# Will this change to a Trainium2 kernel pass its check?

The kernel runs 3 model parts in a row (electra, cnx2, lstm) on the 8 cores of one Trainium2 chip. It is written with Tile and Bass and kept as a source tree under src/, which a build step joins into one file. The check builds it, runs it in the instruction-level simulator with the race detector on, and compares the outputs with a reference. The source before the change passes.

## The change

~~~diff
--- a/src/cnx2/chain.py
+++ b/src/cnx2/chain.py
@@ -1,31 +1,40 @@
 from src.cnx2 import conv, fold, load, mlp, window
 from src.cnx2.config import PIECES
-from src.common.warm import warm
+from src.common.warm import pace
 from src.electra import emit as e_emit
 from src.electra.config import FIRST
 FILL = {
-    ("share", 0): ([("electra attend b", 3), ("cnx2 diagonals 1", 2)], 4),
-    ("sizes", 0): ([("electra emit a", 1), ("cnx2 diagonals 1", 1)], 4),
-    ("down", 0): ([("cnx2 diagonals 1", 3), ("electra b", 1)], 5),
-    ("share", 1): ([("electra b", 3)], 4),
+    ("share", 0): ([("electra attend b", 3), ("cnx2 diagonals 1", 2)], 3),
+    ("sizes", 0): ([("electra emit a", 1), ("cnx2 diagonals 1", 1)], 2),
+    ("down", 0): ([("cnx2 diagonals 1", 3), ("electra b", 1)], 3),
+    ("share", 1): ([("electra b", 3)], 3),
     ("sizes", 1): ([("electra b", 2)], 2),
-    ("down", 1): ([("electra b", 3)], 0),
+    ("down", 1): ([("electra b", 3)], 1),
 }
 def fill(env, stage, b):
-    work, dummies = FILL[stage, b]
+    work, ticks = FILL[stage, b]
     for name, quanta in work:
         env.side.go(name, quanta)
-    warm(env, dummies)
+    pace(env, ticks, 3)
+def convolve(env, b, ready=lambda p: None):
+    norm = conv.start(env, b)
+    ready(0)
+    for p, piece in enumerate(PIECES):
+        if p + 1 < len(PIECES):
+            ready(p + 1)
+        conv.conv(env, b, norm, piece)
+        if p:
+            norm.add(PIECES[p - 1])
+    norm.add(PIECES[-1])
+    return norm
 def run(env):
     env.side.add("electra emit a", e_emit.emit(env, FIRST))
-    norm = conv.start(env, 0)
-    for piece in PIECES:
-        conv.conv(env, 0, norm, piece)
+    norm = convolve(env, 0)
     for b in range(2):
         conv.share(env, b, norm)
         env.stream.advance(f"c_hall_{b}_2")
+        fill(env, "share", b)
         window.residual(env) if b == 0 else fold.residual(env)
-        fill(env, "share", b)
         mlp.up(env, b)
         env.stream.advance(f"c_sizes_{b}")
         fill(env, "sizes", b)
@@ -34,13 +43,12 @@
         env.stream.advance(f"c_got_{b}_2")
         if b == 0:
             load.prepare_bias(env, 1)
-            norm = conv.start(env, 1)
+            fill(env, "down", 0)
+            norm = convolve(env, 1, lambda p: fold.fold(env, 0, p))
         else:
             env.next_round()
-        fill(env, "down", b)
-        for p, piece in enumerate(PIECES):
-            fold.fold(env, b, p)
-            if b == 0:
-                conv.conv(env, 1, norm, piece)
+            fill(env, "down", 1)
+            for p in range(len(PIECES)):
+                fold.fold(env, 1, p)
     env.side.finish("electra emit a")
 
--- a/src/cnx2/conv.py
+++ b/src/cnx2/conv.py
@@ -12,7 +12,6 @@
             nc.tensor.matmul(u[:, i, :], lhsT=diag[:, c * TAPS + j, :], rhs=win[:, c, j : j + OWN], start=j == 0, stop=j == TAPS - 1)
     nc.vector.tensor_copy(norm.tile("ub")[:, at, :], u[:])
     nc.scalar.copy(norm.tile("u")[:, at, :], u[:])
-    norm.add(piece)
 def share(env, b, norm):
     h = env.tile(f"c_h_{b}")
     norm.normalize()
--- a/src/cnx2/fold.py
+++ b/src/cnx2/fold.py
@@ -1,4 +1,4 @@
-from src.cnx2.config import BANKS, HALO, OWN, PIECES
+from src.cnx2.config import BANKS, CT, HALO, OWN, PIECES
 from src.cnx2.load import chan
 from src.common.env import ALU
 from src.common.views import spread
@@ -12,9 +12,10 @@
     for i, c in enumerate(piece):
         nc.vector.scalar_tensor_tensor(out[:, c, :], ps[:, i, :], ls[:, c : c + 1], res[:, c, :], op0=ALU.mult, op1=ALU.add)
     if b == 0:
-        for i, c in enumerate(piece):
-            nc.vector.scalar_tensor_tensor(t("new")[:, c, :], ps[:, i, :], ls[:, c : c + 1], res[:, c, :], op0=ALU.mult, op1=ALU.add)
+        nc.scalar.copy(env.tile("c_new_0")[:, piece[0] : piece[-1] + 1, :], ps[:])
 def residual(env):
-    own = env.tile("c_new_0")[:, :, HALO : HALO + OWN]
-    env.nc.vector.tensor_tensor(env.tile("c_res_1")[:], own, spread(env.tile("c_bls")[:, :, 1], 2, OWN), ALU.add)
+    nc, new, ls, own = env.nc, env.tile("c_new_0"), chan(env, "ls0"), slice(HALO, HALO + OWN)
+    for c in range(CT):
+        nc.vector.scalar_tensor_tensor(new[:, c, own], new[:, c, own], ls[:, c : c + 1], env.tile("c_res_0")[:, c, own], op0=ALU.mult, op1=ALU.add)
+    nc.vector.tensor_tensor(env.tile("c_res_1")[:], new[:, :, own], spread(env.tile("c_bls")[:, :, 1], 2, OWN), ALU.add)
 
--- a/src/cnx2/plan.py
+++ b/src/cnx2/plan.py
@@ -17,7 +17,7 @@
         f"c_up_{b}": ([128, CT, MINE], BF16, "c_load", up),
         f"c_down_{b}": ([128, HT, C], BF16, "c_load", down),
         f"c_win_{b}": ([128, CT, WIN], BF16, first, up),
-        f"c_res_{b}": ([128, CT, win], F32, conv, fold),
+        f"c_res_{b}": ([128, CT, win], F32, conv, "c_up_1" if b == "0" else fold),
         f"c_h_{b}": ([128, CT, OWN], BF16, conv, up),
         f"c_mlp_{b}": ([128, HT, PADDED], BF16, "c_load" if b == "0" else up, down),
         f"c_junk_{b}": ([128, 384], BF16, up, up),
~~~

## Review

The diff moves norm.add out of conv.conv in src/cnx2/conv.py into a new convolve, which adds one piece later, and puts fold.fold calls between. Which tiles does conv.conv read and write per piece, which pool holds its PSUM tile, and what does conv.start prepare?

~~~text
$ cat -n src/cnx2/conv.py | sed -n '1,50p'
1	from src.cnx2.config import BANKS, EPS, OWN, PIECES, TAPS
2	from src.cnx2.load import chan
3	from src.common.norms import ColumnNorm
4	def start(env, b):
5	    return ColumnNorm(env, f"c_n_{b}", BANKS["sums"], chan(env, f"g_a{b}"), EPS)
6	def conv(env, b, norm, piece):
7	    nc, win, diag = env.nc, env.tile(f"c_win_{b}"), env.tile(f"c_diag_{b}")
8	    at = slice(piece[0], piece[-1] + 1)
9	    u = env.arena.turn(BANKS["piece"], [128, len(piece), OWN], name="conv")
10	    for i, c in enumerate(piece):
11	        for j in range(TAPS):
12	            nc.tensor.matmul(u[:, i, :], lhsT=diag[:, c * TAPS + j, :], rhs=win[:, c, j : j + OWN], start=j == 0, stop=j == TAPS - 1)
13	    nc.vector.tensor_copy(norm.tile("ub")[:, at, :], u[:])
14	    nc.scalar.copy(norm.tile("u")[:, at, :], u[:])
15	    norm.add(piece)
16	def share(env, b, norm):
17	    h = env.tile(f"c_h_{b}")
18	    norm.normalize()
19	    for p, piece in enumerate(PIECES):
20	        at = slice(piece[0], piece[-1] + 1)
21	        norm.scaled(h[:, at, :], at)
22	        env.exchange.gather(env.tile(f"c_hall_{b}_{p}")[:], h[:, at, :], "R p k c -> S p R k c")
~~~

conv.conv takes its PSUM tile with arena.turn on BANKS piece, copies it to ub and u, then adds, and conv.start builds a ColumnNorm on BANKS sums from src/common/norms.py. What does ColumnNorm add read, when does its sums tile get allocated, and which start and stop flags depend on piece order?

~~~text
$ cat -n src/common/norms.py | sed -n '1,75p'
1	from dataclasses import dataclass
2	from typing import Any
3	from src.common.env import ALU, BF16, F32
4	from src.common.views import spread
5	from src.common.warm import warm
6	def power(env, out, in_, exponent):
7	    env.nc.gpsimd.tensor_tensor(out, in_, env.tile(exponent)[: in_.shape[0], :].broadcast_to(list(in_.shape)), ALU.pow)
8	def inverse_root(env, out, var, eps, scale=1.0):
9	    env.nc.vector.tensor_scalar(out, var, scale, eps, op0=ALU.mult, op1=ALU.add)
10	    power(env, out, out, "minus_half")
11	def norm_plan(name, tiles, n, first, last):
12	    shape = [128, tiles, n]
13	    return {
14	        f"{name}_u": (shape, F32, first, last),
15	        f"{name}_ub": (shape, BF16, first, last),
16	        f"{name}_c": (shape, F32, first, last),
17	        f"{name}_cg": (shape, F32, first, last),
18	        f"{name}_sq": (shape, BF16, first, last),
19	        f"{name}_small": ([n, 2], F32, first, last),
20	        f"{name}_split": ([n, 2], BF16, first, last),
21	    }
22	@dataclass
23	class ColumnNorm:
24	    env: Any
25	    name: str
26	    banks: tuple
27	    gain: Any
28	    eps: float
29	    mean: Any = None
30	    rstd: Any = None
31	    def tile(self, what):
32	        return self.env.tile(f"{self.name}_{what}")
33	    def add(self, tiles):
34	        nc, ub = self.env.nc, self.tile("ub")
35	        _, count, n = ub.shape
36	        for k in tiles:
37	            if k == 0:
38	                self.mean = self.env.arena.turn(self.banks, [128, n], name="mean")
39	            nc.tensor.matmul(self.mean[:], lhsT=self.env.tile("ones")[:], rhs=ub[:, k, :], start=k == 0, stop=k == count - 1)
40	    def normalize(self):
41	        env, nc, (u, c, cg, sq, small, split) = self.env, self.env.nc, map(self.tile, ("u", "c", "cg", "sq", "small", "split"))
42	        _, tiles, n = u.shape
43	        wide = 1.0 / (128 * tiles)
44	        warm(env, 2)
45	        nc.vector.scalar_tensor_tensor(c[:], spread(self.mean[:], 1, tiles), -wide, u[:], op0=ALU.mult, op1=ALU.add)
46	        nc.vector.tensor_tensor(sq[:], c[:], c[:], ALU.mult)
47	        v = env.arena.turn(self.banks, [n, 1], name="var")
48	        for k in range(tiles):
49	            nc.tensor.matmul(v[:], lhsT=sq[:, k, :], rhs=env.tile("ones")[:, 0:1], start=k == 0, stop=k == tiles - 1)
50	        warm(env, 3)
51	        inverse_root(env, small[:, 1:2], v[:], self.eps, scale=wide)
52	        nc.vector.tensor_tensor(cg[:], c[:], spread(self.gain, 2, n), ALU.mult)
53	        nc.vector.tensor_copy(split[:, 0:1], small[:, 1:2])
54	        nc.vector.tensor_tensor(split[:, 1:2], small[:, 1:2], split[:, 0:1], ALU.subtract)
55	        self.rstd = env.arena.turn(self.banks, [128, n], name="rstd")
56	        for h in range(2):
57	            nc.tensor.matmul(self.rstd[:], lhsT=split[:, h : h + 1].broadcast_to([n, 128]), rhs=env.tile("ident")[:n, :n], start=h == 0, stop=h == 1)
58	    def scaled(self, out, tiles=slice(None)):
59	        cg = self.tile("cg")[:, tiles, :]
60	        self.env.nc.vector.tensor_tensor(out, cg, spread(self.rstd[:], 1, cg.shape[1]), ALU.mult)
~~~

ColumnNorm.add opens its mean tile with arena.turn at tile 0 and stops at the last tile, in the order the pieces are added. In src/cnx2/config.py, imported by conv.py line 1, which banks are piece and sums, how are PIECES cut, and do other BANKS names share those banks?

~~~text
$ cat -n src/cnx2/config.py | sed -n '1,40p'
1	C, HIDDEN, POS, TAPS = 768, 3072, 384, 7
2	CT = C // 128
3	OWN, HALO = 48, 3
4	WIN = OWN + 2 * HALO
5	PADDED = POS + 2 * HALO
6	HT = 3
7	MINE = HT * 128
8	EPS = 1e-6
9	SPLIT = ("core_a", "core_b", "hbm")
10	SHARDS = {}
11	for b in "01":
12	    SHARDS |= {f"cnx2_w_up{b}": (None, SPLIT), f"cnx2_b_up{b}": (SPLIT,), f"cnx2_grn{b}": (SPLIT,), f"cnx2_w_down{b}": (SPLIT, None)}
13	CHANNEL = [(f"cnx2_{n}{b}", 7 if n == "taps" else 1) for b in "01" for n in ("taps", "g_a", "b_a", "b_down", "ls")]
14	HID = [(f"cnx2_{n}{b}", 1) for b in "01" for n in ("b_up", "grn")]
15	PIECES = [(0, 1), (2, 3), (4, 5)]
16	BANKS = {"prepare": (5, 6), "piece": (0, 1, 2), "sums": (3, 4), "up": (0, 1, 2), "total": 3, "down": (0, 1, 2, 3, 4)}
~~~

PIECES are three pairs, piece uses banks 0 to 2, sums banks 3 and 4, and down spans banks 0 to 4. In src/cnx2/fold.py, changed by the diff, which banks does fold.fold turn, what are ps, out, res and ls, and how wide are they next to OWN and HALO?

~~~text
$ cat -n src/cnx2/fold.py | sed -n '1,30p'
1	from src.cnx2.config import BANKS, HALO, OWN, PIECES
2	from src.cnx2.load import chan
3	from src.common.env import ALU
4	from src.common.views import spread
5	def fold(env, b, p):
6	    nc, t = env.nc, lambda n, *p: env.tile("_".join(map(str, ("c", n, b, *p))))
7	    piece, got, res, ls = PIECES[p], t("got", p), t("res"), chan(env, f"ls{b}")
8	    ps = env.arena.turn(BANKS["piece"], [128, len(piece), got.shape[3]], name="fold")
9	    for r in range(8):
10	        nc.tensor.matmul(ps[:], lhsT=env.tile("ident")[:], rhs=got[:, r], start=r == 0, stop=r == 7)
11	    out = env.tile("c_win_1" if b == 0 else "c_y")
12	    for i, c in enumerate(piece):
13	        nc.vector.scalar_tensor_tensor(out[:, c, :], ps[:, i, :], ls[:, c : c + 1], res[:, c, :], op0=ALU.mult, op1=ALU.add)
14	    if b == 0:
15	        for i, c in enumerate(piece):
16	            nc.vector.scalar_tensor_tensor(t("new")[:, c, :], ps[:, i, :], ls[:, c : c + 1], res[:, c, :], op0=ALU.mult, op1=ALU.add)
17	def residual(env):
18	    own = env.tile("c_new_0")[:, :, HALO : HALO + OWN]
19	    env.nc.vector.tensor_tensor(env.tile("c_res_1")[:], own, spread(env.tile("c_bls")[:, :, 1], 2, OWN), ALU.add)
~~~

fold.fold and conv.conv both turn the piece banks 0 to 2; new fold.residual reads c_new_0, ls0 and c_res_0 later, and the diff stretches c_res_0 to c_up_1 in src/cnx2/plan.py. What do conv, fold, win and up stand for there, what dtypes do u, c_new_0 and c_res_0 carry, and until which phase do the ls tile and c_new_0 live?

~~~text
$ cat -n src/cnx2/plan.py | sed -n '1,60p'
1	from src.cnx2.config import C, CHANNEL, CT, HALO, HID, HT, MINE, OWN, PADDED, PIECES, TAPS, WIN
2	from src.common.env import BF16, F32
3	from src.common.norms import norm_plan
4	from src.common.vectors import rows_plan
5	PLAN = rows_plan("c_chan", CHANNEL, C, "c_load", "c_fold_1") | rows_plan("c_hid", HID, MINE, "c_load", "c_fold_1")
6	PLAN |= {
7	    "c_edges": ([128, 10, 2 * 4 * HALO], BF16, "start", "c_window"),
8	    "c_mask": ([128, PADDED], BF16, "c_load", "c_up_0"),
9	    "c_bls": ([128, CT, 2], F32, "c_load", "c_fold_1"),
10	}
11	for b in "01":
12	    win = WIN if b == "0" else OWN
13	    first = "c_window" if b == "0" else "c_fold_0"
14	    conv, up, down, fold = (f"c_{stage}_{b}" for stage in ("conv", "up", "down", "fold"))
15	    PLAN |= {
16	        f"c_diag_{b}": ([128, CT * TAPS, 128], BF16, "c_load", conv),
17	        f"c_up_{b}": ([128, CT, MINE], BF16, "c_load", up),
18	        f"c_down_{b}": ([128, HT, C], BF16, "c_load", down),
19	        f"c_win_{b}": ([128, CT, WIN], BF16, first, up),
20	        f"c_res_{b}": ([128, CT, win], F32, conv, fold),
21	        f"c_h_{b}": ([128, CT, OWN], BF16, conv, up),
22	        f"c_mlp_{b}": ([128, HT, PADDED], BF16, "c_load" if b == "0" else up, down),
23	        f"c_junk_{b}": ([128, 384], BF16, up, up),
24	        f"c_size_{b}": ([128, HT], F32, up, down),
25	        f"c_sizes_{b}": ([128, 8, HT], F32, "start", down),
26	        f"c_scale_{b}": ([128, HT], F32, up, down),
27	        f"c_mean_{b}": ([128, 1], F32, up, down),
28	    }
29	    for p, piece in enumerate(PIECES):
30	        n = len(piece)
31	        PLAN |= {
32	            f"c_hall_{b}_{p}": ([128, 8, n, OWN], BF16, "start", up),
33	            f"c_send_{b}_{p}": ([128, 8, n, win], BF16, down, fold),
34	            f"c_got_{b}_{p}": ([128, 8, n, win], BF16, "start", fold),
35	        }
36	    PLAN |= norm_plan(f"c_n_{b}", CT, OWN, first if b == "0" else "c_fold_0", conv)
37	PLAN |= {
38	    "c_new_0": ([128, CT, WIN], F32, "c_fold_0", "c_up_1"),
39	    "c_y": ([128, CT, OWN], BF16, "c_fold_1", "l_recur"),
40	    "c_rows": ([OWN, C], BF16, "c_emit", "l_recur"),
41	}
42	STAGES = ["c_window", *(f"c_{s}_{b}" for b in "01" for s in ("conv", "up", "down", "fold")), "c_emit"]
~~~

plan.py shows c_new_0 as F32 until c_up_1, c_bls and the channel rows until c_fold_1, and c_res_0 from c_conv_0, where window.residual may write it. The diff swaps warm for pace in chain.py: what are the definitions of pace, warm, turn, advance, go and next_round, and who calls window.residual and fold.residual?

~~~text
$ grep -rnE 'def (pace|warm|turn|advance|go|finish|next_round|tile|prepare_bias|chan|residual|put|place|pack|layout)\b|pace\(|"piece"\]|c_bls|STAGES|c_res_|c_new_' src
src/electra/project.py:37:def residual(env, part):
src/electra/load.py:5:def chan(env, name, kind="cols"):
src/electra/load.py:30:def prepare_bias(env):
src/cnx2/window.py:14:def residual(env):
src/cnx2/window.py:15:    nc, win, res, at = env.nc, env.tile("c_win_0"), env.tile("c_res_0"), bass.ds(env.ranks["vector"] * OWN, WIN)
src/cnx2/window.py:16:    nc.vector.tensor_tensor(res[:], win[:], spread(env.tile("c_bls")[:, :, 0], 2, WIN), ALU.add)
src/cnx2/plan.py:9:    "c_bls": ([128, CT, 2], F32, "c_load", "c_fold_1"),
src/cnx2/plan.py:20:        f"c_res_{b}": ([128, CT, win], F32, conv, fold),
src/cnx2/plan.py:38:    "c_new_0": ([128, CT, WIN], F32, "c_fold_0", "c_up_1"),
src/cnx2/plan.py:42:STAGES = ["c_window", *(f"c_{s}_{b}" for b in "01" for s in ("conv", "up", "down", "fold")), "c_emit"]
src/cnx2/conv.py:9:    u = env.arena.turn(BANKS["piece"], [128, len(piece), OWN], name="conv")
src/cnx2/fold.py:8:    ps = env.arena.turn(BANKS["piece"], [128, len(piece), got.shape[3]], name="fold")
src/cnx2/fold.py:17:def residual(env):
src/cnx2/fold.py:18:    own = env.tile("c_new_0")[:, :, HALO : HALO + OWN]
src/cnx2/fold.py:19:    env.nc.vector.tensor_tensor(env.tile("c_res_1")[:], own, spread(env.tile("c_bls")[:, :, 1], 2, OWN), ALU.add)
src/cnx2/load.py:5:def chan(env, name, kind="cols"):
src/cnx2/load.py:28:        env.nc.vector.tensor_tensor(env.tile("c_bls")[:, :, b], chan(env, f"b_down{b}"), chan(env, f"ls{b}"), ALU.mult)
src/cnx2/load.py:35:def prepare_bias(env, b):
src/schedule.py:5:from src.cnx2.plan import PLAN as C_PLAN, STAGES as C_STAGES
src/schedule.py:23:from src.lstm.plan import PLAN as L_PLAN, STAGES as L_STAGES
src/schedule.py:25:ORDER = ["start", "c_load", "e_project", "e_attend_a", "e_rows_a", *C_STAGES, *L_STAGES, "end"]
src/schedule.py:50:def next_round(env):
src/common/warm.py:5:def warm(env, n, cols=512):
src/common/warm.py:12:def pace(env, ticks, n=2, cycles=CYCLES):
src/common/arena.py:35:    def tile(self, name):
src/common/arena.py:50:    def turn(self, banks, shape, dtype=F32, name="turn"):
src/common/stream.py:37:    def advance(self, key):
src/common/weave.py:11:    def go(self, name, quanta=1):
src/common/weave.py:17:    def finish(self, *names):
src/common/vectors.py:17:def turn(env, name, banks):
src/common/env.py:25:    def tile(self, name):
src/common/norms.py:31:    def tile(self, what):
src/lstm/plan.py:45:STAGES = ["l_recur", "l_tail"]
src/build.py:181:    def place(name):
~~~

The grep found c_new_0 only in plan.py and fold.py, window.residual writes c_res_0, and arena.turn sits in src/common/arena.py line 50. How does the arena place tiles from first and last phases, when may bytes be reused, and what does turn do when the next bank in a list still has readers?

~~~text
$ cat -n src/common/arena.py | sed -n '1,75p'
1	import concourse.bass as bass
2	from src.common.env import BF16, F32
3	SBUF_BYTES = 207 * 1024
4	BANK_BYTES = 2048
5	BANKS = 8
6	SIZE = {BF16: 2, F32: 4}
7	def width(shape, dtype):
8	    n = SIZE[dtype]
9	    for d in shape[1:]:
10	        n *= d
11	    return -(-n // 32) * 32
12	def lay_out(plan, order):
13	    at = {stage: i for i, stage in enumerate(order)}
14	    placed, offsets = [], {}
15	    for name, (shape, dtype, first, last) in sorted(plan.items(), key=lambda kv: (-width(*kv[1][:2]), kv[0])):
16	        a, b, w = at[first], at[last], width(shape, dtype)
17	        assert a <= b, name
18	        busy = sorted((lo, hi) for lo, hi, c, d in placed if not (d < a or b < c))
19	        spot = 0
20	        for lo, hi in busy:
21	            if spot + w <= lo:
22	                break
23	            spot = max(spot, hi)
24	        offsets[name] = spot
25	        placed.append((spot, spot + w, a, b))
26	        assert spot + w <= SBUF_BYTES, f"{name}: SBUF is full at {spot + w}"
27	    return offsets, max(hi for _, hi, _, _ in placed)
28	class Arena:
29	    def __init__(self, tc, stack, plan, order):
30	        self.plan, self.tiles, self.lasting = plan, {}, {}
31	        self.offsets, self.used = lay_out(plan, order)
32	        self.sbuf = stack.enter_context(tc.tile_pool(name="arena", bufs=1))
33	        self.psum = stack.enter_context(tc.tile_pool(name="banks", bufs=1, space=bass.MemoryType.PSUM))
34	        self.turns = {}
35	    def tile(self, name):
36	        if name not in self.tiles:
37	            shape, dtype, _, _ = self.plan[name]
38	            self.tiles[name] = self.sbuf.tile(list(shape), dtype, name=name, tag=name, offset=self.offsets[name])
39	        return self.tiles[name]
40	    def bank(self, at, shape, dtype=F32, name="bank"):
41	        assert at * BANK_BYTES + width(shape, dtype) <= BANKS * BANK_BYTES
42	        return self.psum.tile(list(shape), dtype, name=f"{name}_{at}", tag=f"{name}_{at}_{self.count()}", offset=at * BANK_BYTES)
43	    def fixed(self, key, at, shape, dtype=F32):
44	        if key not in self.lasting:
45	            self.lasting[key] = self.bank(at, shape, dtype, name=key)
46	        return self.lasting[key]
47	    def count(self):
48	        self.turns["n"] = self.turns.get("n", 0) + 1
49	        return self.turns["n"]
50	    def turn(self, banks, shape, dtype=F32, name="turn"):
51	        k = self.turns[banks] = self.turns.get(banks, -1) + 1
52	        return self.bank(banks[k % len(banks)], shape, dtype, name)
~~~

arena.py places by first fit over phases and turn keys its counter by the bank tuple, so fold0, fold1, conv0, fold2, conv1, conv2 step through banks 0 to 2. The diff calls pace(env, ticks, 3): in src/common/warm.py, which bank, tiles and engines does pace use, and what does it wait on?

~~~text
$ cat -n src/common/warm.py | sed -n '1,40p'
1	from src.common.env import BF16, F32
2	JUNK_BANK = 7
3	PLAN = {"junk": ([128, 512], BF16, "start", "end"), "tick": ([128, 2], BF16, "start", "end")}
4	CYCLES = 1200
5	def warm(env, n, cols=512):
6	    nc, ps = env.nc, env.arena.fixed("junk", JUNK_BANK, [128, 512], F32)
7	    for _ in range(n):
8	        nc.tensor.matmul(ps[:, :cols], lhsT=env.tile("ones")[:], rhs=env.tile("junk")[:, :cols], start=True, stop=True)
9	def echo(env, section, token, tile, rhs, n=1):
10	    ps, ones = env.arena.fixed("junk", JUNK_BANK, [128, 512], F32), env.tile("ones")
11	    section.fill(ps, [(ps[:, : rhs.shape[-1]], ones[:], rhs, True, True)] * n, [ones, tile], signal=False, after=[token])
12	def pace(env, ticks, n=2, cycles=CYCLES):
13	    nc, ps, tick = env.nc, env.arena.fixed("junk", JUNK_BANK, [128, 512], F32), env.tile("tick")
14	    for _ in range(ticks):
15	        nc.gpsimd.nop(cycle_cnt=cycles)
16	        nc.gpsimd.memset(tick[:], 1.0)
17	        nc.tensor.matmul(ps[:, :2], lhsT=env.tile("ones")[:], rhs=tick[:], start=True, stop=True)
18	        warm(env, n)
~~~

pace puts nops and a tick memset on gpsimd and a tick matmul on the tensor engine, with the earlier grep naming no call of pace in src. In src/common/stream.py, where advance sits at line 37, what does advance emit, on which engine, and which counts does it wait for around c_hall and c_got?

~~~text
$ cat -n src/common/stream.py | sed -n '1,60p'
1	RING = 12
2	LIMIT = 4_000_000
3	def size(ap):
4	    n = 2
5	    for d in ap.shape:
6	        n *= d
7	    return n
8	class Stream:
9	    def __init__(self, env):
10	        self.env, self.groups, self.vectors_later = env, {}, {}
11	        self.rings = [[env.tc.alloc_semaphore(f"stream_{k}_{n}") for n in range(RING)] for k in range(2)]
12	        self.turn = 0
13	    def load(self, loads, after=None, limit=LIMIT):
14	        nc, ring = self.env.nc, self.rings[self.turn % 2]
15	        self.turn += 1
16	        if after is not None:
17	            nc.sync.keepalive_nop([nc.sync.lower_ap(after)])
18	        sizes = [size(out) for _, out, _ in loads]
19	        done, over = {}, 0
20	        with self.env.tc.tile_critical(name=f"stream_{self.turn}", done=done):
21	            for n, (name, out, in_) in enumerate(loads):
22	                while over < n and (sum(sizes[over : n + 1]) > limit or n - over >= RING):
23	                    nc.sync.wait_ge(ring[over % RING], 16 * (over // RING + 1))
24	                    over += 1
25	                nc.sync.dma_start(out=out, in_=in_).then_inc(ring[n % RING], 16)
26	                done.setdefault((ring[n % RING], 16 * (n // RING + 1)), []).append(self.env.tile(name)[:])
27	    def vectors(self, loads):
28	        for _, out, in_ in loads:
29	            self.env.nc.gpsimd.dma_start(out=out, in_=in_)
30	    def plan(self, groups, loads):
31	        at = 0
32	        for k, (key, (total, limit)) in enumerate(groups.items()):
33	            first = at
34	            while at < len(loads) and (k == len(groups) - 1 or sum(size(out) for _, out, _ in loads[first : at + 1]) <= total):
35	                at += 1
36	            self.groups[key] = (loads[first:at], limit)
37	    def advance(self, key):
38	        self.vectors(self.vectors_later.pop(key, ()))
39	        loads, limit = self.groups.pop(key, ((), 0))
40	        if loads:
41	            self.load(loads, self.env.tile(key)[:], limit)
~~~

advance issues weight loads on sync into later tiles. In src/schedule.py, where ORDER and next_round stand, how are the plans joined, does the joined plan hold tick, which loads follow c_hall and c_got, and what does next_round do beside the last folds?

~~~text
$ cat -n src/schedule.py | sed -n '1,80p'
1	from src.cnx2 import chain as c_chain
2	from src.cnx2 import load as c_load
3	from src.cnx2 import mlp as c_mlp
4	from src.cnx2.config import PIECES, SHARDS as C_SHARDS
5	from src.cnx2.plan import PLAN as C_PLAN, STAGES as C_STAGES
6	from src.common import consts
7	from src.common.arena import Arena
8	from src.common.env import BF16
9	from src.common.exchange import Exchange
10	from src.common.pipeline import Pipeline
11	from src.common.stream import LIMIT, Stream
12	from src.common.warm import warm
13	from src.common.weave import Side
14	from src.electra import chain as e_chain
15	from src.electra import load as e_load
16	from src.electra import project as e_project
17	from src.electra.config import SHARDS as E_SHARDS
18	from src.electra.plan import PLAN as E_PLAN
19	from src.lstm import chain as l_chain
20	from src.lstm import load as l_load
21	from src.lstm import recur as l_recur
22	from src.lstm.config import CHUNKS, SHARDS as L_SHARDS, STEPS
23	from src.lstm.plan import PLAN as L_PLAN, STAGES as L_STAGES
24	SHARDS = E_SHARDS | C_SHARDS | L_SHARDS
25	ORDER = ["start", "c_load", "e_project", "e_attend_a", "e_rows_a", *C_STAGES, *L_STAGES, "end"]
26	PLAN = consts.PLAN | E_PLAN | C_PLAN | L_PLAN
27	LATE = {"e_attend_b": "c_up_0", "e_rows_b": "c_emit", "e_emit_a": "c_fold_1", "e_emit_b": "l_recur", "c_emit_": "l_recur"}
28	def settle(plan):
29	    early = {"e_attend_b": "e_rows_a", "e_rows_b": "e_rows_a", "e_emit_a": "c_conv_0", "e_emit_b": "c_conv_0", "c_emit": "c_fold_1"}
30	    return {name: (shape, dtype, early.get(first, first), LATE.get(last, last)) for name, (shape, dtype, first, last) in plan.items()}
31	def plan_loads(env):
32	    ll = l_load.loads(env)
33	    small, now = e_load.loads(env)
34	    env.stream.vectors(small + c_load.vector_loads(env))
35	    env.stream.vectors_later = {"e_got_a": ll["small"]}
36	    env.stream.load(now)
37	    rest = c_load.loads(env, 0) + c_load.loads(env, 1) + ll["in"] + ll["back"] + ll["out"] + ll["up"] + ll["down"]
38	    sizes = {"e_got_a": 3.6, "c_edges": 1.2, "c_hall_0_2": 0.6, "c_sizes_0": 0.5, "c_got_0_2": 1.3, "c_hall_1_2": 0.6, "c_sizes_1": 0.5, "c_got_1_2": 0.7}
39	    env.stream.plan({key: (mb * 1e6, LIMIT) for key, mb in sizes.items()} | {"l_xin": (0, 300_000)}, rest)
40	def open_first_round(env):
41	    y0 = env.dram["y0"] = env.nc.dram_tensor("y0_rows", [640, 512], BF16)
42	    names = ["e_got_a", "c_edges", "e_got_b", "c_sizes_0", "c_sizes_1"]
43	    names += [f"c_{t}_{b}_{p}" for t in ("hall", "got") for b in range(2) for p in range(len(PIECES))]
44	    env.exchange.open(3 + 2 * (2 * len(PIECES) + 1) + 1, [env.tile(n)[:] for n in names] + [y0[:, :]])
45	def open_second_round(env):
46	    y1 = env.dram["y1"] = env.nc.dram_tensor("y1_rows", [384, 768], BF16)
47	    y2 = env.dram["y2"] = env.nc.dram_tensor("y2_rows", [384, 1536], BF16)
48	    names = ["l_xin", "l_trail", "l_rows", *(f"l_{t}_{i}" for i in range(len(CHUNKS)) for t in ("all_stats", "hin", "hall"))]
49	    env.exchange.open(3 + STEPS + 1 + sum(4 if steps == 1 else 6 for _, steps in CHUNKS), [env.tile(n)[:] for n in names] + [env.dram["y0"][:, :], y1[:, :], y2[:, :]], stream="lstm")
50	def next_round(env):
51	    env.exchange.close()
52	    open_second_round(env)
53	    l_recur.share_first(env)
54	def run(env, stack):
55	    nc, tc = env.nc, env.tc
56	    env.arena = Arena(tc, stack, settle(PLAN), ORDER)
57	    print("SBUF bytes per partition:", env.arena.used)
58	    env.exchange, env.stream, env.side = Exchange(env), Stream(env), Side()
59	    env.next_round = lambda: next_round(env)
60	    env.pipes = {name: Pipeline(env, name) for name in ("chain", "side")}
61	    with tc.manual_schedule():
62	        e_load.first(env)
63	        consts.make(env)
64	        warm(env, 11)
65	        env.ranks = {"sync": nc.sync.partition_id(), "vector": nc.vector.partition_id(), "gpsimd": nc.gpsimd.partition_id()}
66	        e_project.set_ones(env)
67	        c_load.edges(env)
68	        c_mlp.clear_edges(env)
69	        l_load.clear_pads(env)
70	        open_first_round(env)
71	        plan_loads(env)
72	        e_chain.run(env)
73	        c_chain.run(env)
74	        env.side.add("lstm prepare", l_load.prepare(env))
75	        l_chain.run(env)
76	        env.exchange.close()
~~~

schedule.py joins consts.PLAN with the others, loads a group at c_hall_1_2 before fold.residual, and settle starts no electra tile in c_down_1, but its lines did not show whether tick is included. Which plans name phases from c_conv_0 to c_fold_1, who imports warm.PLAN, and where is nop with cycle_cnt used?

~~~text
$ grep -rnE '"c_(up|down|fold|conv)_[01]"|common(\.| import )warm|warm\.PLAN|WARM|"tick"|nop\(|"c_emit"|PLAN = ' src
src/electra/chain.py:3:from src.common.warm import warm
src/electra/plan.py:5:PLAN = rows_plan("e_chan", CHANNEL, D, "start", "e_rows_b") | {
src/electra/attend.py:2:from src.common.warm import warm
src/cnx2/chain.py:3:from src.common.warm import warm
src/cnx2/mlp.py:7:from src.common.warm import echo
src/cnx2/plan.py:5:PLAN = rows_plan("c_chan", CHANNEL, C, "c_load", "c_fold_1") | rows_plan("c_hid", HID, MINE, "c_load", "c_fold_1")
src/cnx2/plan.py:8:    "c_mask": ([128, PADDED], BF16, "c_load", "c_up_0"),
src/cnx2/plan.py:9:    "c_bls": ([128, CT, 2], F32, "c_load", "c_fold_1"),
src/cnx2/plan.py:13:    first = "c_window" if b == "0" else "c_fold_0"
src/cnx2/plan.py:36:    PLAN |= norm_plan(f"c_n_{b}", CT, OWN, first if b == "0" else "c_fold_0", conv)
src/cnx2/plan.py:38:    "c_new_0": ([128, CT, WIN], F32, "c_fold_0", "c_up_1"),
src/cnx2/plan.py:39:    "c_y": ([128, CT, OWN], BF16, "c_fold_1", "l_recur"),
src/cnx2/plan.py:40:    "c_rows": ([OWN, C], BF16, "c_emit", "l_recur"),
src/cnx2/plan.py:42:STAGES = ["c_window", *(f"c_{s}_{b}" for b in "01" for s in ("conv", "up", "down", "fold")), "c_emit"]
src/schedule.py:12:from src.common.warm import warm
src/schedule.py:26:PLAN = consts.PLAN | E_PLAN | C_PLAN | L_PLAN
src/schedule.py:27:LATE = {"e_attend_b": "c_up_0", "e_rows_b": "c_emit", "e_emit_a": "c_fold_1", "e_emit_b": "l_recur", "c_emit_": "l_recur"}
src/schedule.py:29:    early = {"e_attend_b": "e_rows_a", "e_rows_b": "e_rows_a", "e_emit_a": "c_conv_0", "e_emit_b": "c_conv_0", "c_emit": "c_fold_1"}
src/common/warm.py:3:PLAN = {"junk": ([128, 512], BF16, "start", "end"), "tick": ([128, 2], BF16, "start", "end")}
src/common/warm.py:13:    nc, ps, tick = env.nc, env.arena.fixed("junk", JUNK_BANK, [128, 512], F32), env.tile("tick")
src/common/warm.py:15:        nc.gpsimd.nop(cycle_cnt=cycles)
src/common/stream.py:17:            nc.sync.keepalive_nop([nc.sync.lower_ap(after)])
src/common/consts.py:2:from src.common import warm
src/common/consts.py:4:PLAN = warm.PLAN | {
src/common/norms.py:5:from src.common.warm import warm
src/lstm/chain.py:2:from src.common.warm import warm
src/lstm/plan.py:5:PLAN = rows_plan("l_hid", HID, MINE, "c_load", "l_tail")
src/lstm/plan.py:7:    "l_xin": ([128, 8, XK, 48], BF16, "c_fold_1", "l_recur"),
src/lstm/plan.py:8:    "l_x": ([128, XK, 384], BF16, "c_fold_1", "l_recur"),
src/lstm/plan.py:10:    "l_in2": ([128, XK, GATES, OWN], BF16, "c_load", "c_fold_1"),
src/lstm/plan.py:20:    "l_c0": ([128, WIDE], BF16, "c_load", "c_fold_1"),
src/lstm/plan.py:24:    "l_trail": ([128, STEPS + 1, 8, 2, SEQ], BF16, "c_fold_1", "l_tail"),
src/lstm/plan.py:31:        f"l_res_{i}": ([n, OWN], BF16, "c_fold_1", "l_tail"),
src/lstm/plan.py:34:        f"l_all_stats_{i}": ([n, 8, 6], F32, "c_fold_1", "l_tail"),
src/lstm/plan.py:39:        f"l_hin_{i}": ([128, KT, n], BF16, "c_fold_1", "l_tail"),
src/lstm/plan.py:41:        f"l_hall_{i}": ([128, 8, HT, n], BF16, "c_fold_1", "l_tail"),
src/lstm/plan.py:44:PLAN[f"l_rows"] = ([CHUNKS[-1][1] * SEQ, 8, OWN], BF16, "c_fold_1", "l_tail")
~~~

No SBUF total is printed so far, so the margin under arena.py line 26 stays open. The orders read at fold.py, conv.py, norms.py, plan.py and schedule.py gave no hazard that fires. Does the changed kernel pass the build, the race detector and the comparison?

## Verdict

1. The change interleaves fold0, fold1, conv0, fold2, conv1, conv2 and delays norm.add. Six piece turns step through three banks (arena.py 50-52). fold2 takes fold0's bank; fold0's vector and scalar readers precede it in program order, and conv0's copies do not wait for fold2, so no cycle appears.
2. Each conv piece reads c_win_1 channels that its own fold wrote earlier. The adds keep order 0 to 5, so the start and stop flags at norms.py 37-39 hold.
3. c_new_0 now holds the raw sum in F32. residual applies ls0 and c_res_0 before c_res_1. c_new_0 has no other user in src by the grep, so the value is the same.
4. c_res_0 is now read after share of block 1. Formerly it ended at c_fold_0; plan.py now keeps it to c_up_1, the end of c_new_0, and ls0 and c_bls live to c_fold_1. The late tiles quoted in the LSTM plan start at c_fold_1, and settle moves the first phases e_attend_b, e_rows_b, e_emit_a and e_emit_b to e_rows_a or c_conv_0, and cnx2's c_emit to c_fold_1.
5. pace uses tick, which consts.PLAN includes, and bank 7. gpsimd and tensor engine alternate in program order. How the library lowers nop was not read: open, likely harmless.
6. The quanta per fill are unchanged. The Side and Exchange code was not read: open, likely harmless.
7. The heaviest risk is SBUF space for the stretched 1312 bytes; the total is unknown, so it is open, likely covered by c_diag_0 ending at c_conv_0.

Forecast: passes.

## The check

~~~text
tile_stack_electra_cnx2_lstm.py: 37 modules, 1345 lines
Relative error of output 0 in the simulator: 2.749e-03
Relative error of output 1 in the simulator: 4.247e-03
Relative error of output 2 in the simulator: 5.148e-03
1 passed
~~~

## What the pass rests on

The run passed with relative errors up to 5.148e-03, without showing why. conv for block 1 reads c_win_1 channels that only an earlier fold of the same piece can have filled, by ready in the new convolve. Which library check reports a read of tile bytes that no earlier instruction wrote, at the build or in the run?

~~~text
$ grep -rnE 'uninitialized|potentially conflicting|before (it is |being )?written|never written|not been written|unwritten' lib/concourse
(library or docs, not printed)
~~~

The grep pointed to lib/concourse/bass_interp_rust.pyi lines 453 to 465, where a run-time option, on by default, raises on unwritten bytes or another tensor's bytes; it showed no build check of that kind. Which lines of src write c_win_1, and does anything besides fold.fold fill it?

~~~text
$ grep -rnE 'c_win_|ready\(|\.conv\(|fold\.fold' src
src/cnx2/chain.py:21:    ready(0)
src/cnx2/chain.py:24:            ready(p + 1)
src/cnx2/chain.py:25:        conv.conv(env, b, norm, piece)
src/cnx2/chain.py:47:            norm = convolve(env, 1, lambda p: fold.fold(env, 0, p))
src/cnx2/chain.py:52:                fold.fold(env, 1, p)
src/cnx2/window.py:6:    env.nc.vector.tensor_copy(env.tile("c_win_0")[:, 0:4, HALO : HALO + OWN], yT)
src/cnx2/window.py:7:    env.nc.vector.tensor_copy(env.tile("c_win_0")[:, 4:6, HALO : HALO + OWN], yT[:, 0:2])
src/cnx2/window.py:9:    nc, win, r = env.nc, env.tile("c_win_0"), env.ranks["vector"]
src/cnx2/window.py:15:    nc, win, res, at = env.nc, env.tile("c_win_0"), env.tile("c_res_0"), bass.ds(env.ranks["vector"] * OWN, WIN)
src/cnx2/plan.py:19:        f"c_win_{b}": ([128, CT, WIN], BF16, first, up),
src/cnx2/conv.py:7:    nc, win, diag = env.nc, env.tile(f"c_win_{b}"), env.tile(f"c_diag_{b}")
src/cnx2/fold.py:11:    out = env.tile("c_win_1" if b == 0 else "c_y")
~~~

The grep shows fold.py line 11 as the place in src that names c_win_1 for writing, besides conv.py line 7, which reads it. chain.py line 21 alone calls ready(0). Does lib/concourse/tile.py or its Rust stub refuse at the build a read of a tile region that nothing wrote earlier?

~~~text
$ grep -rnE '(read|reads|reading).{0,40}(no write|without a write|no writer|not written|before any write|before.{0,15}write|has no)' lib/concourse
(library or docs, not printed)
~~~

That grep showed no build refusal of unwritten reads in lib/concourse. fold.py line 11 is the place that names c_win_1 for writing, and ready(0) at chain.py line 21 runs fold 0 ahead of the loop. If fold 0 follows the convolutions, does the run stop on c_win_1?

ready(0) before the loop in convolve guards the order in which fold 0 fills channels 0 and 1 of c_win_1 before conv of piece 0 reads them at conv.py line 12. Without it, the matmul should read c_win_1 bytes never written through that tensor, and the uninitialized-read check should stop the run. The later folds stay ahead of their pieces, and block 0 passes the default ready, which does nothing.

~~~diff
--- a/src/cnx2/chain.py
+++ b/src/cnx2/chain.py
@@ -18,7 +18,6 @@
     pace(env, ticks, 3)
 def convolve(env, b, ready=lambda p: None):
     norm = conv.start(env, b)
-    ready(0)
     for p, piece in enumerate(PIECES):
         if p + 1 < len(PIECES):
             ready(p + 1)
@@ -26,6 +25,7 @@
         if p:
             norm.add(PIECES[p - 1])
     norm.add(PIECES[-1])
+    ready(0)
     return norm
 def run(env):
     env.side.add("electra emit a", e_emit.emit(env, FIRST))
~~~

bad read: the build succeeds, and in the simulator a tensor-engine matmul of conv at conv.py line 12 raises on c_win_1, whose channel 0 bytes are uninitialized or belong to another tensor.

~~~text
tile_stack_electra_cnx2_lstm.py: 37 modules, 1345 lines
E   concourse.bass_interp.WorkerFailure: Worker process crashed during simulation: 2 (exit code 1), 3 (exit code 1), 5 (exit code 1)
E   Worker 2 raised RuntimeError: Attempt to read data for sbuf tensor c_win_1_1468 (id: 129) accessed memory that's potentially conflicting with
E     - c_diag_0_694 (debug: Some(OpDebugInfo(OpDebugInfoData { op_name: None, tensorizer_id: None, filename: Some("tile_stack_electra_cnx2_lstm.py"), lineno: Some(264), bass_funcname: Some("common_arena__Arena.tile"), kernel_name: Some("test_tile_stack_electra_cnx2_lstm:timed_kernel"), 
E    [len(self.mem_ids) = 223]
E   caused by RuntimeError: in instruction I-1474: OpDebugInfo(OpDebugInfoData { op_name: None, tensorizer_id: None, filename: Some("tile_stack_electra_cnx2_lstm.py"), lineno: Some(619), bass_funcname: Some("cnx2_conv__conv"), kernel_name: Some("test_tile_stack_electra_cnx2_lstm:timed_kernel"), 
E   (The other workers' errors are in this exception's `raised`, and on stderr.)
1 failed
~~~

## Why

In the changed src/cnx2/chain.py, convolve calls ready(0) before its loop and, for each piece p but the last, ready(p + 1) before conv.conv of piece p. For block 1, fold.fold(env, 0, p) therefore writes each pair of c_win_1 channels ahead of the conv.conv that reads it, and the check passed. With ready(0) moved behind the last norm.add, the run failed: worker 2 reported, at an instruction of conv, a read of c_win_1 potentially conflicting with c_diag_0. The runs do not isolate the life of c_res_0, the scaling of c_new_0, the delayed norm.add or pace. In the source before the change and in the passing version, each block 1 piece was folded into c_win_1 before its convolution and the check passed; with piece 0 folded after its convolution, it failed.

Read before the verdict: src/cnx2/conv.py:1-50, src/common/norms.py:1-75, src/cnx2/config.py:1-40, src/cnx2/fold.py:1-30, src/cnx2/plan.py:1-60, src/common/arena.py:1-75, src/common/warm.py:1-40, src/common/stream.py:1-60, src/schedule.py:1-80.
